# Will this change to a Trainium2 kernel pass its check?

The kernel runs 3 model parts in a row (tinystar, lstm, stablelm) on the 8 cores of one Trainium2 chip. It is written with Tile and Bass and kept as a source tree under src/, which a build step joins into one file. The check builds it, runs it in the instruction-level simulator with the race detector on, and compares the outputs with a reference. The source before the change passes.

## The change

~~~diff
--- a/src/common/norm.py
+++ b/src/common/norm.py
@@ -22,7 +22,7 @@
     nc = k.nc
     for i in range(n):
         s = source(i)
-        if i % 3 == 2:
+        if i % 2:
             nc.scalar.activation(out=out[:, i, :], in_=ps[:, s * P : (s + 1) * P], func=ACT.Identity, scale=gain[:, i : i + 1], bias=bias[:, i : i + 1])
             continue
         k.mark = nc.vector.tensor_scalar(out=out[:, i, :], in0=ps[:, s * P : (s + 1) * P], scalar1=gain[:, i : i + 1], scalar2=bias[:, i : i + 1], op0=ALU.mult, op1=ALU.add)
--- a/src/lstm/config.py
+++ b/src/lstm/config.py
@@ -3,7 +3,7 @@
 K = WIDTH // P
 ROWS = STEPS * SEQS
 SKIP = 256
-PARTS = ((0, 6), (6, 8))
+PARTS = ((0, 7), (7, 8))
 NEXT_ROWS = 128
 SOURCE_K = 6
 I, F, G, O = range(4)
--- a/src/lstm/plan.py
+++ b/src/lstm/plan.py
@@ -2,7 +2,7 @@
 from src.common.arena import Span
 from src.common.kit import BF16, CORES, F32
 from src.tinystar.config import RUN
-from src.lstm.config import GATES, K, NEXT_ROWS, P, PARTS, ROWS, SEQS, SOURCE_K, STEPS, WIDTH
+from src.lstm.config import GATES, K, NEXT_ROWS, P, ROWS, SEQS, SOURCE_K, STEPS, WIDTH
 LOAD, HAND, LAST = "t1.attend", "hand", "l7"
 def spans():
     out = [
@@ -18,11 +18,10 @@
         Span("l_xT2", [P, CORES, 2, SOURCE_K, RUN], BF16, HAND, LAST),
         Span("l_x_own", [P, ROWS], BF16, HAND, LAST),
         Span("l_next", [NEXT_ROWS, P], BF16, "l1", "l2"),
-        Span("l_y1", [SEQS, STEPS, P], BF16, HAND, LAST),
+        Span("l_y1", [SEQS, STEPS, P], BF16, HAND, "end"),
     ]
     used = ["l0", "l2"] + [f"l{min(s, STEPS - 1)}" for s in range(2, STEPS + 1)]
     out += [Span(f"l_state{s}", [P, K, SEQS], BF16, HAND, used[s]) for s in range(STEPS + 1)]
-    out += [Span("l_y1_all", [SEQS, CORES, (PARTS[1][1] - PARTS[1][0]) * P], BF16, "l7", "end")]
     out += [Span(f"l_mine{s}", [P, SEQS], BF16, HAND, LAST) for s in range(2)]
     out += [Span(f"l_cell{s}", [P, SEQS], F32, HAND, LAST) for s in range(2)]
     out += [Span(f"l_act{s}", [P, 8, SEQS], F32, HAND, LAST) for s in range(2)]
--- a/src/lstm/project.py
+++ b/src/lstm/project.py
@@ -11,16 +11,16 @@
     at, count = s * SEQS, min(SEQS, NEXT_ROWS - s * SEQS)
     if count > 0:
         nc.vector.tensor_copy(a.tile("l_next")[at : at + count, :], ps[0:count, :])
-def buffer(k):
-    return k.nc.dram_tensor("y1_first", [CORES, SEQS, (PARTS[0][1] - PARTS[0][0]) * P], BF16)[:, :, :]
+def buffer(k, part):
+    first, last = PARTS[part]
+    return k.nc.dram_tensor(f"y1_all{part}", [CORES, SEQS, (last - first) * P], BF16)[:, :, :]
 def send(k, part):
     first, last = PARTS[part]
     y1 = k.arena.tile("l_y1")[:, first:last, :].rearrange("p s n -> p (s n)")
     return k.exchange.to_first(f"y1{part}", y1)
 def store(k, part, every):
     first, last = PARTS[part]
-    order = "c p" if part == 0 else "p c"
-    view = k.outs[1].rearrange(f"(s p) (c n) -> {order} s n", p=SEQS, n=P)
+    view = k.outs[1].rearrange("(s p) (c n) -> c p s n", p=SEQS, n=P)
     def rows():
         for s in range(first, last):
             k.nc.sync.dma_start(out=view[:, :, s, :], in_=every[:, :, (s - first) * P : (s - first + 1) * P])
--- a/src/schedule.py
+++ b/src/schedule.py
@@ -6,11 +6,11 @@
 from src.lstm import load as l_load, plan as l_plan, project as l_project, start as l_start, step as l_step
 from src.lstm.config import PAIR, PARTS, STEPS
 from src.stablelm import inputs as s_inputs, load as s_load, plan as s_plan, project as s_project, qkv as s_qkv, rope, score, soft, value
-from src.stablelm.config import CHUNKS, HELD, K as K_BLOCKS, LOADS, SCORES, TURNS, VALUES
+from src.stablelm.config import CHUNKS, HELD, K as K_BLOCKS, LOADS, SCORES, TURNS
 from src.tinystar import attend, ffn, finish, load as t_load, plan as t_plan, project as t_project, qkv as t_qkv
 from src.tinystar.config import LAYERS, P, RUN
 STAGES = ["setup"] + [f"t{i}.{s}" for i in range(LAYERS) for s in ("norm", "qkv", "attend", "proj", "ffn")]
-STAGES += ["hand"] + [f"l{s}" for s in range(STEPS)] + ["svalue", "sproj", "end"]
+STAGES += ["hand"] + [f"l{s}" for s in range(STEPS)] + ["end"]
 def all_spans():
     return consts.spans("setup", "end") + warm.spans("setup", "l7") + stream.spans("setup", "t1.ffn") + t_plan.spans() + l_plan.spans() + s_plan.spans()
 WARM_NORM, WARM_EXCHANGE = 12, 12
@@ -54,38 +54,32 @@
 def lstm(k, y0, y0T, between):
     slots = {n: flat(k.arena.tile(f"l_xT{n[1]}"), 2) for n in ("x1", "x2")}
     slots |= {f"state{s}": k.arena.tile(f"l_state{s}")[:] for s in range(1, STEPS + 1)}
-    slots |= {"x3": k.arena.tile("s_x")[:], "y0": finish.buffer(k), "y10": l_project.buffer(k)}
+    slots |= {"x3": k.arena.tile("s_x")[:], "mixT": flat(k.arena.tile("s_mixT_all"), 2)}
+    slots |= {"y0": finish.buffer(k), "y2": s_project.buffer(k)} | {f"y1{n}": l_project.buffer(k, n) for n in range(len(PARTS))}
     with k.exchange.session(slots), by_hand(k, "PE", "DVE", "ACT", "POOL"):
         l_start.inputs(k, y0T)
         twice = l_start.state(k)
         l_start.own_block(k)
-        k.stream.hold(slots["x2"])
-        states = [k.arena.tile("l_state0")[:]]
+        states, banks = [k.arena.tile("l_state0")[:]], l_step.input_parts(k, 0)
         for s in range(STEPS):
-            if s % PAIR == 0:
-                banks = l_step.input_parts(k, s)
-            if s != HELD:
-                between.loads(s, None)
             if s == 2:
                 l_project.step_rows(k, 1, states[2])
                 s_inputs.gather(k)
             l_step.state_part(k, s, banks, states[s])
             mine, twice = l_step.cell(k, s, banks, twice)
             states.append(l_step.spread(k, s, mine))
-            if s == 3:
-                between.y0 = k.exchange.to_first("y0", y0[:])
+            between.sends(s, y0)
+            between.loads(s, slots["x3"] if s == HELD else None)
             if s not in (0, 2):
                 l_project.step_rows(k, s - 1, states[s])
-            if s == HELD:
-                between.loads(s, slots["x3"])
-            between.step(s)
+            between.first(s)
+            if s % PAIR == 1 and s + 1 < STEPS:
+                banks = l_step.input_parts(k, s + 1)
+            between.then(s)
             if s < 2:
                 warm.products(k, WARM_EXCHANGE, 7)
-            if s == 5:
-                finish.store(k, between.y0)
-            if s == PARTS[0][1]:
-                between.y1 = l_project.send(k, 0)
         l_project.step_rows(k, STEPS - 1, states[STEPS])
+        between.last()
 class Between:
     def __init__(self, k):
         self.k, self.raw = k, {}
@@ -104,36 +98,52 @@
     def turns(self, s):
         for chunk in TURNS.get(s, ()):
             self.turn(chunk)
-    def step(self, s):
+    def sends(self, s, y0):
+        if s == 3:
+            self.y0 = self.k.exchange.to_first("y0", y0[:])
+        if s == 5:
+            finish.store(self.k, self.y0)
+        if s == STEPS - 1:
+            self.y1 = l_project.send(self.k, 0)
+    def first(self, s):
         k = self.k
         if s == 2:
             self.hT = s_qkv.normed(k)
         if s == 3:
-            ps = s_qkv.start(k)
-            s_qkv.products(k, ps, self.hT, range(K_BLOCKS))
-            self.qkv = s_qkv.rows(k, ps)
+            self.ps = s_qkv.start(k)
+            s_qkv.products(k, self.ps, self.hT, range(K_BLOCKS))
+        if s == 5:
+            self.scores(s)
+            self.p = soft.softmax(k, score.stored(k, self.ps))
+    def then(self, s):
+        k = self.k
+        if s == 3:
+            self.qkv = s_qkv.rows(k, self.ps)
             rope.turn(k, self.qkv)
-            self.qd = score.columns(k, self.qkv)
+            self.qd, self.ps = score.columns(k, self.qkv), score.start(k)
             score.new_key(k, self.qkv)
-        if s == 4:
-            self.ps = score.start(k)
-        if s in SCORES:
-            for c in range(*SCORES[s]):
-                score.past(k, self.ps, self.qd, c)
+        self.turns(s)
+        if s in (3, 4):
+            self.scores(s)
         if s == 5:
-            self.p = soft.softmax(k, score.stored(k, self.ps))
             self.new_ps = value.new_part(k, self.qkv)
-            self.pd = value.columns(k, self.p)
+            self.pd, self.ps = value.columns(k, self.p), value.start(k)
         if s == 6:
-            self.ps = value.start(k)
-        if s in VALUES:
-            for c in range(*VALUES[s]):
+            for c in range(CHUNKS):
                 value.past(k, self.ps, self.pd, c)
-        self.turns(s)
-def stablelm(k, begun):
-    for c in range(VALUES[STEPS - 1][1], CHUNKS):
-        value.past(k, begun.ps, begun.pd, c)
-    return value.mix(k, begun.ps, begun.new_ps)
+            self.mixT = value.mix(k, self.ps, self.new_ps)
+            s_load.out_weight(k)
+        if s == 7:
+            s_project.output(k, self.mixT)
+    def scores(self, s):
+        for c in range(*SCORES[s]):
+            score.past(self.k, self.ps, self.qd, c)
+    def last(self):
+        k = self.k
+        y1 = l_project.send(k, 1)
+        s_project.store(k)
+        l_project.store(k, 0, self.y1)
+        l_project.store(k, 1, y1)
 def run(tc, ctx, kit):
     k = kit
     k.arena = Arena(tc, ctx, all_spans(), STAGES)
@@ -145,12 +155,4 @@
     s_load.vectors(k)
     score.clear(k)
     lstm(k, y0, y0T, begun)
-    last = {"y11": k.arena.tile("l_y1_all")[:], "y2": k.arena.tile("s_y2_all")[:], "mixT": flat(k.arena.tile("s_mixT_all"), 2)}
-    with k.exchange.session(last):
-        s_load.out_weight(k)
-        l_project.store(k, 0, begun.y1)
-        mixT = stablelm(k, begun)
-        y1 = l_project.send(k, 1)
-        l_project.store(k, 1, y1)
-        s_project.output(k, mixT)
 
--- a/src/stablelm/config.py
+++ b/src/stablelm/config.py
@@ -13,9 +13,8 @@
 CHUNKS = SEQS // CHUNK
 RAWS = 3
 TURN = 4
-LOADS = {2: (0, 1, 2), 3: (3, 4, 5, 6, 7, 8), 4: (9, 10, 11, 12), 5: (13,), 6: (14, 15)}
+LOADS = {2: (0, 1, 2), 3: (3, 4, 5, 6, 7, 8), 4: (9, 10, 11), 5: (12, 13), 6: (14, 15)}
 TURNS = {2: (0, 1), 3: (2, 3, 4), 4: (5, 6, 7)}
 HELD = 2
-SCORES = {4: (0, 4), 5: (4, 8)}
-VALUES = {6: (0, 4), 7: (4, 7)}
+SCORES = {3: (0, 2), 4: (2, 5), 5: (5, 8)}
 
--- a/src/stablelm/plan.py
+++ b/src/stablelm/plan.py
@@ -4,15 +4,14 @@
 from src.stablelm.config import CHUNK, CHUNKS, HALF, HEAD, HI, K, LO, LOADS, OWN, OWN_WIDTH, P, PAST, RAWS, ROT, SCORES, SEQS, TURNS
 PARAM_ROWS = 2 * K
 def spans():
-    z = "end"
     out = norm.spans("s", HALF, "l2", "l2") + params.spans("s", PARAM_ROWS, "hand", "hand", "l2")
     out += [
         Span("s_w_qkv", [P, K, 3 * OWN_WIDTH], BF16, "t0.attend", "l3"),
-        Span("s_w_o", [P, K, OWN_WIDTH], BF16, "l7", z),
+        Span("s_w_o", [P, K, OWN_WIDTH], BF16, "l6", "l7"),
         Span("s_b_qkv", [1, 3 * OWN_WIDTH], BF16, "hand", "l3"),
         Span("s_turn", [P, 2 * ROT], BF16, "hand", "l3"),
-        Span("s_x", [P, CORES, P], BF16, "hand", z),
-        Span("s_x_own", [P, OWN_WIDTH], BF16, "l2", z),
+        Span("s_x", [P, CORES, P], BF16, "hand", "l2"),
+        Span("s_x_own", [P, OWN_WIDTH], BF16, "l2", "l7"),
         Span("s_hT", [P, K, P], BF16, "l2", "l3"),
         Span("s_qkv", [P, 3 * OWN_WIDTH], F32, "l3", "l5"),
         Span("s_rot", [P, 4, 2 * OWN, ROT], F32, "l3", "l3"),
@@ -23,19 +22,18 @@
         Span("s_sT", [P, SEQS * OWN], F32, "l5", "l5"),
         Span("s_p", [P, LO, OWN, HI], BF16, "l5", "l5"),
         Span("s_e", [P, OWN, LO, HI], F32, "l5", "l5"),
-        Span("s_pd", [P, SEQS, LO, OWN], BF16, "hand", "svalue"),
+        Span("s_pd", [P, SEQS, LO, OWN], BF16, "hand", "l6"),
         Span("s_pv", [P, OWN_WIDTH], BF16, "l5", "l5"),
-        Span("s_mixT", [P, 2, P], BF16, "svalue", "svalue"),
-        Span("s_mix_half", [P, 2, P], F32, "svalue", "svalue"),
-        Span("s_odd", [HEAD, SEQS, OWN], F32, "svalue", "svalue"),
-        Span("s_mixT_all", [P, CORES, 2, P], BF16, "l7", z),
-        Span("s_y2", [P, OWN_WIDTH], BF16, "sproj", z),
-        Span("s_y2_all", [P, CORES, OWN_WIDTH], BF16, "l7", z),
+        Span("s_mixT", [P, 2, P], BF16, "l6", "l6"),
+        Span("s_mix_half", [P, 2, P], F32, "l6", "l6"),
+        Span("s_odd", [HEAD, SEQS, OWN], F32, "l6", "l6"),
+        Span("s_mixT_all", [P, CORES, 2, P], BF16, "hand", "l7"),
+        Span("s_y2", [P, OWN_WIDTH], BF16, "l7", "end"),
     ]
     turned = {c: f"l{s}" for s, chunks in TURNS.items() for c in chunks}
     come = {c: f"l{s}" for s, chunks in LOADS.items() for c in chunks}
     out += [Span(f"s_k{i}", [P, CHUNK, LO * HEAD], BF16, turned[i], "l4" if i < SCORES[4][1] else "l5") for i in range(CHUNKS)]
     out += [Span(f"s_raw{i}", [P, CHUNK, LO * HEAD], BF16, come[i], "l4") for i in range(RAWS)]
-    out += [Span(f"s_v{i}", [P, CHUNK, LO * HEAD], BF16, come[CHUNKS + i], "svalue") for i in range(CHUNKS)]
+    out += [Span(f"s_v{i}", [P, CHUNK, LO * HEAD], BF16, come[CHUNKS + i], "l6") for i in range(CHUNKS)]
     return out
 
--- a/src/stablelm/project.py
+++ b/src/stablelm/project.py
@@ -1,5 +1,7 @@
-from src.common.kit import ALU
-from src.stablelm.config import K, OWN_WIDTH, P
+from src.common.kit import ALU, BF16, CORES
+from src.stablelm.config import K, OWN_WIDTH, P, SEQS
+def buffer(k):
+    return k.nc.dram_tensor("y2_all", [CORES, SEQS, OWN_WIDTH], BF16)[:, :, :]
 def output(k, mixT):
     nc, a = k.nc, k.arena
     ps, w = a.bank(4, [P, OWN_WIDTH]), a.tile("s_w_o")
@@ -7,6 +9,8 @@
         nc.tensor.matmul(ps[:], lhsT=mixT[:, i // 2, i % 2, :], rhs=w[:, i, :], start=i == 0, stop=i == K - 1)
     mine = a.tile("s_y2")
     nc.vector.tensor_tensor(out=mine[:], in0=ps[:], in1=a.tile("s_x_own")[:], op=ALU.add)
-    every = k.exchange.to_first("y2", mine[:])
-    k.exchange.on_first(lambda: nc.sync.dma_start(out=k.outs[2], in_=every.rearrange("p c f -> p (c f)")))
+    k.y2 = k.exchange.to_first("y2", mine[:])
+def store(k):
+    view = k.outs[2].rearrange("b (c n) -> c b n", c=CORES)
+    k.exchange.on_first(lambda: k.nc.sync.dma_start(out=view, in_=k.y2))
 
~~~

## Review

The change merges two exchange sessions into one, moves several StableLM spans to earlier stages and reorders the LSTM step loop. What does the present src/schedule.py hold, with its stages and loop?

~~~text
$ cat -n src/schedule.py | sed -n '1,80p'
1	from src.common import consts, stream, warm
2	from src.common.arena import Arena
3	from src.common.exchange import Exchange
4	from src.common.order import by_hand
5	from src.common.stream import Stream
6	from src.lstm import load as l_load, plan as l_plan, project as l_project, start as l_start, step as l_step
7	from src.lstm.config import PAIR, PARTS, STEPS
8	from src.stablelm import inputs as s_inputs, load as s_load, plan as s_plan, project as s_project, qkv as s_qkv, rope, score, soft, value
9	from src.stablelm.config import CHUNKS, HELD, K as K_BLOCKS, LOADS, SCORES, TURNS, VALUES
10	from src.tinystar import attend, ffn, finish, load as t_load, plan as t_plan, project as t_project, qkv as t_qkv
11	from src.tinystar.config import LAYERS, P, RUN
12	STAGES = ["setup"] + [f"t{i}.{s}" for i in range(LAYERS) for s in ("norm", "qkv", "attend", "proj", "ffn")]
13	STAGES += ["hand"] + [f"l{s}" for s in range(STEPS)] + ["svalue", "sproj", "end"]
14	def all_spans():
15	    return consts.spans("setup", "end") + warm.spans("setup", "l7") + stream.spans("setup", "t1.ffn") + t_plan.spans() + l_plan.spans() + s_plan.spans()
16	WARM_NORM, WARM_EXCHANGE = 12, 12
17	def flat(tile, lead):
18	    names = " ".join("abc"[: len(tile.shape) - lead])
19	    return tile[:].rearrange(f"p r {names} -> p r ({names})") if len(tile.shape) > 3 else tile[:]
20	def tinystar(k):
21	    x_in = t_load.tokens(k)
22	    t_load.norms(k)
23	    t_load.weights(k, 0, "kv")
24	    k.stream.hold(x_in[P - RUN :])
25	    t_load.weights(k, 0, "q")
26	    t_load.vectors(k)
27	    with k.exchange.session({f"kv{i}": k.arena.tile(f"t_kv_all{i}")[:] for i in range(LAYERS)}):
28	        for layer in range(LAYERS):
29	            hT = t_qkv.normed(k, layer, 0, 7, x_in if layer == 0 else None)
30	            every = t_qkv.keys_values(k, layer, hT)
31	            if layer == 0:
32	                t_load.mask(k)
33	                t_load.blanks(k)
34	            k.stream.hold(every)
35	            for part in ("o", "up", "down"):
36	                t_load.weights(k, layer, part)
37	            if layer == 0:
38	                s_load.weights(k)
39	                for part in ("kv", "q"):
40	                    t_load.weights(k, 1, part)
41	            else:
42	                l_load.weights(k)
43	            qz, out = t_qkv.queries(k, layer, hT)
44	            warm.products(k, WARM_EXCHANGE, 6, out)
45	            keys, values = t_qkv.spread(k, every)
46	            mixT = attend.attend(k, qz, keys, values)
47	            out = t_project.attention_out(k, layer, mixT)
48	            warm.products(k, WARM_NORM, 4, out)
49	            hT = t_qkv.normed(k, layer, 1, 5)
50	            out = ffn.ffn(k, layer, hT)
51	            if layer + 1 < LAYERS:
52	                warm.products(k, WARM_NORM, 4, out)
53	    return finish.rounded(k)
54	def lstm(k, y0, y0T, between):
55	    slots = {n: flat(k.arena.tile(f"l_xT{n[1]}"), 2) for n in ("x1", "x2")}
56	    slots |= {f"state{s}": k.arena.tile(f"l_state{s}")[:] for s in range(1, STEPS + 1)}
57	    slots |= {"x3": k.arena.tile("s_x")[:], "y0": finish.buffer(k), "y10": l_project.buffer(k)}
58	    with k.exchange.session(slots), by_hand(k, "PE", "DVE", "ACT", "POOL"):
59	        l_start.inputs(k, y0T)
60	        twice = l_start.state(k)
61	        l_start.own_block(k)
62	        k.stream.hold(slots["x2"])
63	        states = [k.arena.tile("l_state0")[:]]
64	        for s in range(STEPS):
65	            if s % PAIR == 0:
66	                banks = l_step.input_parts(k, s)
67	            if s != HELD:
68	                between.loads(s, None)
69	            if s == 2:
70	                l_project.step_rows(k, 1, states[2])
71	                s_inputs.gather(k)
72	            l_step.state_part(k, s, banks, states[s])
73	            mine, twice = l_step.cell(k, s, banks, twice)
74	            states.append(l_step.spread(k, s, mine))
75	            if s == 3:
76	                between.y0 = k.exchange.to_first("y0", y0[:])
77	            if s not in (0, 2):
78	                l_project.step_rows(k, s - 1, states[s])
79	            if s == HELD:
80	                between.loads(s, slots["x3"])
~~~

The change adds y11, y2 and mixT to the session of the states, where y10 already stands. How does src/common/exchange.py order sends, arrivals and buffers?

~~~text
$ cat -n src/common/exchange.py | sed -n '1,80p'
1	from contextlib import contextmanager
2	from concourse.bass import MemoryType
3	from concourse.libnrt import CoreAddress, get_dma_mask_from_physical
4	from concourse.replica_groups import logical_to_physical_core_id
5	from src.common.kit import CORES
6	from src.common.order import ENGINES
7	ARMS = 128
8	GROUPS = [list(range(CORES))]
9	class Exchange:
10	    def __init__(self, k):
11	        self.k, self.cc, self.slots = k, None, {}
12	    @contextmanager
13	    def session(self, slots):
14	        with self.k.tc.collective(replica_groups=GROUPS, shared_outs=list(slots.values()), sems=len(slots)) as cc:
15	            self.cc, self.slots = cc, {n: (ap, sem) for (n, ap), sem in zip(slots.items(), cc.sems)}
16	            yield
17	        self.cc, self.slots = None, {}
18	    def gather(self, name, mine, pattern="R p f -> S p R f"):
19	        out, sem = self.slots[name]
20	        inc = self.cc.remote_dma_broadcast_einops(out, mine, remote_sem=sem, repeat=pattern)
21	        self.cc.wait_inc(sem, inc, acquire=[out])
22	        return out
23	    def to_first(self, name, mine):
24	        out, sem = self.slots[name]
25	        self.k.nc.scalar.dma_start(out=slot(out, 0), in_=mine)
26	        arrived = sum(bin(route(r, r)[1]).count("1") for r in range(1, CORES))
27	        for arm in self.k.tc.SwitchCoreId([ENGINES["POOL"]], n=ARMS):
28	            rank = arm.logical % CORES
29	            if rank:
30	                first, mask = route(arm.logical, rank)
31	                self.cc.remote_dma(slot(out, rank), mine, remote_sem=sem, pid=first.pnc, routing_id=first.rid, dma_engine_mask=mask)
32	            else:
33	                self.cc.wait_inc(sem, arrived, acquire=[out])
34	        return out
35	    def on_first(self, store):
36	        with self.k.tc.issue_after(self.k.stream.last):
37	            for arm in self.k.tc.SwitchCoreId([ENGINES["SP"]], n=ARMS):
38	                if arm.logical % CORES == 0:
39	                    store()
40	def slot(buffer, rank):
41	    return buffer[:, rank] if buffer.space == MemoryType.SB else buffer[rank]
42	def route(logical, rank):
43	    here, there = logical_to_physical_core_id(logical, 0), logical_to_physical_core_id(logical - rank, 0)
44	    return CoreAddress.from_physical(there), get_dma_mask_from_physical(here, there)
~~~

exchange.py showed one semaphore per slot and, at lines 40-41, SBUF buffers indexed by rank on their second axis and other buffers on their first. Spans move from svalue to l6 and from sproj to l7, so bytes may be shared anew. How does src/common/arena.py place spans and refuse overlaps?

~~~text
$ cat -n src/common/arena.py | sed -n '1,80p'
1	import random
2	import concourse.bass as bass
3	from concourse import mybir
4	SBUF_LIMIT = 192 * 1024
5	BANK_BYTES = 2048
6	ALIGN = 64
7	WIDTH = {mybir.dt.float32: 4, mybir.dt.int32: 4, mybir.dt.uint32: 4, mybir.dt.bfloat16: 2}
8	def per_partition(shape, dtype):
9	    n = WIDTH[dtype]
10	    for d in shape[1:]:
11	        n *= d
12	    return n
13	class Span:
14	    def __init__(self, name, shape, dtype, first, last, at=None):
15	        self.name, self.shape, self.dtype = name, list(shape), dtype
16	        self.first, self.last, self.at = first, last, at
17	        self.bytes = -(-per_partition(shape, dtype) // ALIGN) * ALIGN
18	def lay(order, live):
19	    done, found = [], {}
20	    for s in order:
21	        a, b = live[s.name]
22	        at = s.at or 0
23	        for lo, hi in sorted((found[o.name], found[o.name] + o.bytes) for o in done if live[o.name][0] <= b and a <= live[o.name][1]):
24	            if at + s.bytes <= lo:
25	                break
26	            assert s.at is None or hi <= at, f"{s.name} is pinned on used bytes"
27	            at = max(at, hi)
28	        found[s.name] = at
29	        done.append(s)
30	    return found, max(found[s.name] + s.bytes for s in order)
31	def place(spans, stages):
32	    index = {s: i for i, s in enumerate(stages)}
33	    live = {s.name: (index[s.first], index[s.last]) for s in spans}
34	    shake, best = random.Random(1), None
35	    for n in range(400):
36	        weight = {s.name: s.bytes * shake.uniform(1 - n / 400, 1) for s in spans}
37	        found, top = lay(sorted(spans, key=lambda s: (s.at is None, -weight[s.name], live[s.name][0])), live)
38	        best = min(best or (top, found), (top, found), key=lambda x: x[0])
39	        if best[0] <= SBUF_LIMIT:
40	            return best[1]
41	    raise AssertionError(f"the plan takes {best[0]} bytes of a partition, {SBUF_LIMIT} are there")
42	class Arena:
43	    def __init__(self, tc, ctx, spans, stages):
44	        assert len({s.name for s in spans}) == len(spans), "two spans share a name"
45	        self.spans = {s.name: s for s in spans}
46	        self.offsets = place(spans, stages)
47	        self.sbuf = ctx.enter_context(tc.tile_pool(name="arena", bufs=1))
48	        self.psum = ctx.enter_context(tc.tile_pool(name="banks", bufs=1, space=bass.MemoryType.PSUM))
49	        self.made, self.count = {}, 0
50	    def tile(self, name):
51	        if name not in self.made:
52	            s = self.spans[name]
53	            self.made[name] = self.sbuf.tile(s.shape, s.dtype, name=name, tag=name, offset=self.offsets[name])
54	        return self.made[name]
55	    def fresh(self, name, shape=None, dtype=None):
56	        s = self.spans[name]
57	        self.count += 1
58	        shape, dtype = shape or s.shape, dtype or s.dtype
59	        assert per_partition(shape, dtype) <= s.bytes, f"{name}: {shape} does not fit"
60	        label = f"{name}_{self.count}"
61	        return self.sbuf.tile(list(shape), dtype, name=label, tag=label, offset=self.offsets[name])
62	    def bank(self, number, shape, dtype=mybir.dt.float32):
63	        self.count += 1
64	        n = per_partition(shape, dtype)
65	        assert number * BANK_BYTES + n <= 8 * BANK_BYTES
66	        label = f"bank{number}_{self.count}"
67	        return self.psum.tile(list(shape), dtype, name=label, tag=label, offset=number * BANK_BYTES)
~~~

The lines of arena.py show that spans with overlapping stage ranges never share bytes, and tile() at lines 50-54 makes a tile once, at first use. The change makes columns 0 to 6 of l_y1 part 0 and column 7 part 1, and sends part 0 at stage 7 and part 1 after the loop. How does src/lstm/project.py write l_y1 and the store views?

~~~text
$ cat -n src/lstm/project.py | sed -n '1,40p'
1	from src.common.kit import BF16, CORES
2	from src.lstm.config import K, NEXT_ROWS, P, PARTS, SEQS
3	def step_rows(k, s, state):
4	    nc, a = k.nc, k.arena
5	    ps = a.bank(3, [SEQS, P])
6	    nc.tensor.matmul(ps[:], lhsT=k.consts.ones[:, :SEQS], rhs=a.tile("l_b_o")[:], start=True, stop=False)
7	    nc.tensor.matmul(ps[:], lhsT=a.tile("l_x_own")[:, s * SEQS : (s + 1) * SEQS], rhs=k.consts.ident[:], start=False, stop=False)
8	    for i in range(K):
9	        nc.tensor.matmul(ps[:], lhsT=state[:, i, :], rhs=a.tile("l_w_o")[:, i, :], start=False, stop=i == K - 1)
10	    nc.vector.tensor_copy(a.tile("l_y1")[:, s, :], ps[:])
11	    at, count = s * SEQS, min(SEQS, NEXT_ROWS - s * SEQS)
12	    if count > 0:
13	        nc.vector.tensor_copy(a.tile("l_next")[at : at + count, :], ps[0:count, :])
14	def buffer(k):
15	    return k.nc.dram_tensor("y1_first", [CORES, SEQS, (PARTS[0][1] - PARTS[0][0]) * P], BF16)[:, :, :]
16	def send(k, part):
17	    first, last = PARTS[part]
18	    y1 = k.arena.tile("l_y1")[:, first:last, :].rearrange("p s n -> p (s n)")
19	    return k.exchange.to_first(f"y1{part}", y1)
20	def store(k, part, every):
21	    first, last = PARTS[part]
22	    order = "c p" if part == 0 else "p c"
23	    view = k.outs[1].rearrange(f"(s p) (c n) -> {order} s n", p=SEQS, n=P)
24	    def rows():
25	        for s in range(first, last):
26	            k.nc.sync.dma_start(out=view[:, :, s, :], in_=every[:, :, (s - first) * P : (s - first + 1) * P])
27	    k.exchange.on_first(rows)
~~~

project.py line 10 writes l_y1 column s, and the new loop calls sends(s), hence send(k, 0) over columns 0 to 6, before step_rows(k, s - 1) for the same s. Column 6 may be unwritten at that send. Is STEPS 8, and what sizes does src/lstm/config.py give?

~~~text
$ cat -n src/lstm/config.py | sed -n '1,30p'
1	P = 128
2	STEPS, SEQS, WIDTH, GATES = 8, 96, 1024, 4
3	K = WIDTH // P
4	ROWS = STEPS * SEQS
5	SKIP = 256
6	PARTS = ((0, 6), (6, 8))
7	NEXT_ROWS = 128
8	SOURCE_K = 6
9	I, F, G, O = range(4)
10	BANKS = ((G, I), (F,), (O,))
11	PAIR = 2
~~~

STEPS is 8. A second hazard is that the arena no longer fits, since s_mixT_all now lives from hand and s_w_o from l6, which would stop the build first. What sizes does src/stablelm/config.py give for the caches and chunks?

~~~text
$ cat -n src/stablelm/config.py | sed -n '1,30p'
1	P = 128
2	SEQS, WIDTH, HEADS, HEAD, PAST = 128, 2048, 32, 64, 128
3	HALF = WIDTH // 2
4	K, KHALF = WIDTH // P, HALF // P
5	OWN = HEADS // 8
6	OWN_WIDTH = OWN * HEAD
7	LO = 4
8	HI = PAST // LO
9	PAIR = HEAD // 2
10	ROT = 8
11	SCALE, EPS = 0.125, 1e-6
12	CHUNK = 16
13	CHUNKS = SEQS // CHUNK
14	RAWS = 3
15	TURN = 4
16	LOADS = {2: (0, 1, 2), 3: (3, 4, 5, 6, 7, 8), 4: (9, 10, 11, 12), 5: (13,), 6: (14, 15)}
17	TURNS = {2: (0, 1), 3: (2, 3, 4), 4: (5, 6, 7)}
18	HELD = 2
19	SCORES = {4: (0, 4), 5: (4, 8)}
20	VALUES = {6: (0, 4), 7: (4, 7)}
~~~

The sizes of the StableLM spans that the change does not print are still needed for the byte sum per stage. What spans does src/stablelm/plan.py hold in full, and between which stages?

~~~text
$ cat -n src/stablelm/plan.py | sed -n '1,45p'
1	from src.common import norm, params
2	from src.common.arena import Span
3	from src.common.kit import BF16, CORES, F32
4	from src.stablelm.config import CHUNK, CHUNKS, HALF, HEAD, HI, K, LO, LOADS, OWN, OWN_WIDTH, P, PAST, RAWS, ROT, SCORES, SEQS, TURNS
5	PARAM_ROWS = 2 * K
6	def spans():
7	    z = "end"
8	    out = norm.spans("s", HALF, "l2", "l2") + params.spans("s", PARAM_ROWS, "hand", "hand", "l2")
9	    out += [
10	        Span("s_w_qkv", [P, K, 3 * OWN_WIDTH], BF16, "t0.attend", "l3"),
11	        Span("s_w_o", [P, K, OWN_WIDTH], BF16, "l7", z),
12	        Span("s_b_qkv", [1, 3 * OWN_WIDTH], BF16, "hand", "l3"),
13	        Span("s_turn", [P, 2 * ROT], BF16, "hand", "l3"),
14	        Span("s_x", [P, CORES, P], BF16, "hand", z),
15	        Span("s_x_own", [P, OWN_WIDTH], BF16, "l2", z),
16	        Span("s_hT", [P, K, P], BF16, "l2", "l3"),
17	        Span("s_qkv", [P, 3 * OWN_WIDTH], F32, "l3", "l5"),
18	        Span("s_rot", [P, 4, 2 * OWN, ROT], F32, "l3", "l3"),
19	        Span("s_q", [P, OWN_WIDTH], BF16, "l3", "l3"),
20	        Span("s_prod", [P, OWN_WIDTH], F32, "l3", "l3"),
21	        Span("s_qd", [P, SEQS, 2, OWN], BF16, "hand", "l5"),
22	        Span("s_new", [P, 8, OWN], F32, "l3", "l5"),
23	        Span("s_sT", [P, SEQS * OWN], F32, "l5", "l5"),
24	        Span("s_p", [P, LO, OWN, HI], BF16, "l5", "l5"),
25	        Span("s_e", [P, OWN, LO, HI], F32, "l5", "l5"),
26	        Span("s_pd", [P, SEQS, LO, OWN], BF16, "hand", "svalue"),
27	        Span("s_pv", [P, OWN_WIDTH], BF16, "l5", "l5"),
28	        Span("s_mixT", [P, 2, P], BF16, "svalue", "svalue"),
29	        Span("s_mix_half", [P, 2, P], F32, "svalue", "svalue"),
30	        Span("s_odd", [HEAD, SEQS, OWN], F32, "svalue", "svalue"),
31	        Span("s_mixT_all", [P, CORES, 2, P], BF16, "l7", z),
32	        Span("s_y2", [P, OWN_WIDTH], BF16, "sproj", z),
33	        Span("s_y2_all", [P, CORES, OWN_WIDTH], BF16, "l7", z),
34	    ]
35	    turned = {c: f"l{s}" for s, chunks in TURNS.items() for c in chunks}
36	    come = {c: f"l{s}" for s, chunks in LOADS.items() for c in chunks}
37	    out += [Span(f"s_k{i}", [P, CHUNK, LO * HEAD], BF16, turned[i], "l4" if i < SCORES[4][1] else "l5") for i in range(CHUNKS)]
38	    out += [Span(f"s_raw{i}", [P, CHUNK, LO * HEAD], BF16, come[i], "l4") for i in range(RAWS)]
39	    out += [Span(f"s_v{i}", [P, CHUNK, LO * HEAD], BF16, come[CHUNKS + i], "svalue") for i in range(CHUNKS)]
40	    return out
~~~

Whether l_y1 is written by any other line before the send decides the hazard on column 6. Which lines across the whole of src/ name l_y1, l_next, step_rows or l_project.send?

~~~text
$ grep -rnE 'l_y1|l_next|step_rows|l_project\.send|def send' src
src/schedule.py:70:                l_project.step_rows(k, 1, states[2])
src/schedule.py:78:                l_project.step_rows(k, s - 1, states[s])
src/schedule.py:87:                between.y1 = l_project.send(k, 0)
src/schedule.py:88:        l_project.step_rows(k, STEPS - 1, states[STEPS])
src/schedule.py:148:    last = {"y11": k.arena.tile("l_y1_all")[:], "y2": k.arena.tile("s_y2_all")[:], "mixT": flat(k.arena.tile("s_mixT_all"), 2)}
src/schedule.py:153:        y1 = l_project.send(k, 1)
src/lstm/project.py:3:def step_rows(k, s, state):
src/lstm/project.py:10:    nc.vector.tensor_copy(a.tile("l_y1")[:, s, :], ps[:])
src/lstm/project.py:13:        nc.vector.tensor_copy(a.tile("l_next")[at : at + count, :], ps[0:count, :])
src/lstm/project.py:16:def send(k, part):
src/lstm/project.py:18:    y1 = k.arena.tile("l_y1")[:, first:last, :].rearrange("p s n -> p (s n)")
src/lstm/plan.py:20:        Span("l_next", [NEXT_ROWS, P], BF16, "l1", "l2"),
src/lstm/plan.py:21:        Span("l_y1", [SEQS, STEPS, P], BF16, HAND, LAST),
src/lstm/plan.py:25:    out += [Span("l_y1_all", [SEQS, CORES, (PARTS[1][1] - PARTS[1][0]) * P], BF16, "l7", "end")]
src/stablelm/inputs.py:5:    every = k.exchange.gather("x3", k.arena.tile("l_next")[:])
~~~

The grep over src/ shows project.py line 10 as the one writer of l_y1, so send(k, 0) at stage 7 precedes the write of column 6. The span of s_x now ends at l2, and its readers outside the session setup decide that hazard. Which lines in src/ name s_x, s_x_own, x3, k.mark, s_mixT_all or s_y2?

~~~text
$ grep -rnE 's_x|x3|\.mark|s_mixT_all|s_y2|behind\(' src
src/schedule.py:57:    slots |= {"x3": k.arena.tile("s_x")[:], "y0": finish.buffer(k), "y10": l_project.buffer(k)}
src/schedule.py:80:                between.loads(s, slots["x3"])
src/schedule.py:148:    last = {"y11": k.arena.tile("l_y1_all")[:], "y2": k.arena.tile("s_y2_all")[:], "mixT": flat(k.arena.tile("s_mixT_all"), 2)}
src/common/norm.py:28:        k.mark = nc.vector.tensor_scalar(out=out[:, i, :], in0=ps[:, s * P : (s + 1) * P], scalar1=gain[:, i : i + 1], scalar2=bias[:, i : i + 1], op0=ALU.mult, op1=ALU.add)
src/common/stream.py:26:            behind(k, section, self.last, "stream order")
src/common/order.py:5:def behind(k, later, earlier, why):
src/stablelm/inputs.py:5:    every = k.exchange.gather("x3", k.arena.tile("l_next")[:])
src/stablelm/inputs.py:8:    k.nc.sync.dma_start(out=k.arena.tile("s_x_own")[:], in_=src.rearrange("p c f -> p (c f)"))
src/stablelm/project.py:8:    mine = a.tile("s_y2")
src/stablelm/project.py:9:    nc.vector.tensor_tensor(out=mine[:], in0=ps[:], in1=a.tile("s_x_own")[:], op=ALU.add)
src/stablelm/plan.py:14:        Span("s_x", [P, CORES, P], BF16, "hand", z),
src/stablelm/plan.py:15:        Span("s_x_own", [P, OWN_WIDTH], BF16, "l2", z),
src/stablelm/plan.py:31:        Span("s_mixT_all", [P, CORES, 2, P], BF16, "l7", z),
src/stablelm/plan.py:32:        Span("s_y2", [P, OWN_WIDTH], BF16, "sproj", z),
src/stablelm/plan.py:33:        Span("s_y2_all", [P, CORES, OWN_WIDTH], BF16, "l7", z),
src/stablelm/qkv.py:7:    unit = norm.centre(k, "s", a.tile("s_x")[:].rearrange("p c f -> p (c f)"), HALF, EPS, 512)
~~~

The grep shows no reader of s_x past stage 2. Which library lines say what a read of a tile region without a writer raises?

~~~text
$ grep -rnE 'without (a |any )?(prior |earlier )?writ|no (prior |earlier )?(write|writer)|another tensor|reads? of (un|memory|freed|SBUF)|Read of|last written by|different tensor' lib/concourse
(library or docs, not printed)
~~~

The library grep pointed to bass_interp_rust.pyi line 462 for a rule on unwritten bytes. Does that rule cover DMA reads too?

~~~text
$ cat -n lib/concourse/bass_interp_rust.pyi | sed -n '440,475p'
(library or docs, not printed)
~~~

With check_uninitialized_reads on, which is its default, the stub has a read raise if its bytes were not written yet or were last written by way of a different tensor; the lines read do not mention DMA. Does the check stop on l_y1 column 6?

## Verdict

1. The change makes PARTS ((0, 7), (7, 8)), merges two sessions into one and moves send(k, 0) from the end of stage 6 into Between.sends at stage 7.
2. Before: the send of columns 0 to 5 (project.py line 18) stood after step_rows(k, 5, states[6]) at schedule.py line 78, firing at s == PARTS[0][1], which was 6.
3. Now at s = 7 = STEPS - 1, sends(s, y0) stands before step_rows(k, 6, states[7]). The grep over src/ shows project.py line 10 as the one writer of l_y1. Columns 0 to 5 are written by then; column 6 is not, yet the slice 0:7 is read by exchange.py line 25 on ACT and line 31 by remote DMA.
4. The simulator stub (bass_interp_rust.pyi lines 461-463) says that, with check_uninitialized_reads on (its default), a read of bytes not written yet, or last written by way of a different tensor, raises. The risk that weighs most therefore likely fires.
5. Memory: at l4 the value tiles fall from five to four of 8192 bytes, s_mixT_all adds 4096 and s_x frees 2048; a fit is likely, not proven.
6. s_x has no reader found after stage 2. k.mark has no reader in src/.
7. Sixteen session semaphores remain open, weighed as minor.

Forecast: bad read.

## The check

~~~text
tile_stack_tinystar_lstm_stablelm.py: 39 modules, 1236 lines
E   concourse.bass_interp.WorkerFailure: Worker process crashed during simulation: 1 (exit code 1), 2 (exit code 1), 3 (exit code 1), 4 (exit code 1), 5 (exit code 1), 6 (exit code 1), 7 (exit code 1)
E   Worker 1 raised RuntimeError: Attempt to read data for sbuf tensor l_y1_2154 (id: 188) accessed memory that's potentially conflicting with
E     - t_vT_129_1259 (debug: Some(OpDebugInfo(OpDebugInfoData { op_name: None, tensorizer_id: None, filename: Some("tile_stack_tinystar_lstm_stablelm.py"), lineno: Some(80), bass_funcname: Some("common_arena__Arena.fresh"), kernel_name: Some("test_tile_stack_tinystar_lstm_stablelm:timed_kernel"), 
E    [len(self.mem_ids) = 250]
E   caused by RuntimeError: in instruction I-3615: OpDebugInfo(OpDebugInfoData { op_name: None, tensorizer_id: None, filename: Some("tile_stack_tinystar_lstm_stablelm.py"), lineno: Some(121), bass_funcname: Some("common_exchange__Exchange.to_first"), kernel_name: Some("test_tile_stack_tinystar_lstm_stablelm:timed_kernel"), 
E   (The other workers' errors are in this exception's `raised`, and on stderr.)
1 failed
~~~

## Finding the cause

The run stopped in Exchange.to_first on l_y1 against bytes of t_vT, a bad read as named. What do the changed lines of src/schedule.py look like around the loop, sends and first, and which step of the loop stands before the send at stage 7?

~~~text
$ cat -n src/schedule.py | sed -n '54,125p'
54	def lstm(k, y0, y0T, between):
55	    slots = {n: flat(k.arena.tile(f"l_xT{n[1]}"), 2) for n in ("x1", "x2")}
56	    slots |= {f"state{s}": k.arena.tile(f"l_state{s}")[:] for s in range(1, STEPS + 1)}
57	    slots |= {"x3": k.arena.tile("s_x")[:], "mixT": flat(k.arena.tile("s_mixT_all"), 2)}
58	    slots |= {"y0": finish.buffer(k), "y2": s_project.buffer(k)} | {f"y1{n}": l_project.buffer(k, n) for n in range(len(PARTS))}
59	    with k.exchange.session(slots), by_hand(k, "PE", "DVE", "ACT", "POOL"):
60	        l_start.inputs(k, y0T)
61	        twice = l_start.state(k)
62	        l_start.own_block(k)
63	        states, banks = [k.arena.tile("l_state0")[:]], l_step.input_parts(k, 0)
64	        for s in range(STEPS):
65	            if s == 2:
66	                l_project.step_rows(k, 1, states[2])
67	                s_inputs.gather(k)
68	            l_step.state_part(k, s, banks, states[s])
69	            mine, twice = l_step.cell(k, s, banks, twice)
70	            states.append(l_step.spread(k, s, mine))
71	            between.sends(s, y0)
72	            between.loads(s, slots["x3"] if s == HELD else None)
73	            if s not in (0, 2):
74	                l_project.step_rows(k, s - 1, states[s])
75	            between.first(s)
76	            if s % PAIR == 1 and s + 1 < STEPS:
77	                banks = l_step.input_parts(k, s + 1)
78	            between.then(s)
79	            if s < 2:
80	                warm.products(k, WARM_EXCHANGE, 7)
81	        l_project.step_rows(k, STEPS - 1, states[STEPS])
82	        between.last()
83	class Between:
84	    def __init__(self, k):
85	        self.k, self.raw = k, {}
86	    def load(self, chunk):
87	        if chunk < CHUNKS:
88	            self.raw[chunk] = s_load.keys(self.k, chunk)
89	        else:
90	            s_load.values(self.k, chunk - CHUNKS)
91	    def turn(self, chunk):
92	        s_load.turn(self.k, chunk, self.raw.pop(chunk))
93	    def loads(self, s, arrived):
94	        if arrived is not None:
95	            self.k.stream.hold(arrived)
96	        for chunk in LOADS.get(s, ()):
97	            self.load(chunk)
98	    def turns(self, s):
99	        for chunk in TURNS.get(s, ()):
100	            self.turn(chunk)
101	    def sends(self, s, y0):
102	        if s == 3:
103	            self.y0 = self.k.exchange.to_first("y0", y0[:])
104	        if s == 5:
105	            finish.store(self.k, self.y0)
106	        if s == STEPS - 1:
107	            self.y1 = l_project.send(self.k, 0)
108	    def first(self, s):
109	        k = self.k
110	        if s == 2:
111	            self.hT = s_qkv.normed(k)
112	        if s == 3:
113	            self.ps = s_qkv.start(k)
114	            s_qkv.products(k, self.ps, self.hT, range(K_BLOCKS))
115	        if s == 5:
116	            self.scores(s)
117	            self.p = soft.softmax(k, score.stored(k, self.ps))
118	    def then(self, s):
119	        k = self.k
120	        if s == 3:
121	            self.qkv = s_qkv.rows(k, self.ps)
122	            rope.turn(k, self.qkv)
123	            self.qd, self.ps = score.columns(k, self.qkv), score.start(k)
124	            score.new_key(k, self.qkv)
125	        self.turns(s)
~~~

Whether the failing tensor and instruction agree with the send of part 0 should be checked on the full output as well. Which lines of check.log name l_y1 or to_first?

~~~text
$ grep -rnE 'l_y1|to_first|potentially|RuntimeError|uninit' check.log
17:RuntimeError: in instruction I-3619: OpDebugInfo(OpDebugInfoData { op_name: None, tensorizer_id: None, filename: Some("tile_stack_tinystar_lstm_stablelm.py"), lineno: Some(127), bass_funcname: Some("common_exchange__Exchange.to_first"), kernel_name: Some("test_tile_stack_tinystar_l
33:RuntimeError: Attempt to read data for sbuf tensor l_y1_2154 (id: 188) accessed memory that's potentially conflicting with
37:RuntimeError: in instruction I-3615: OpDebugInfo(OpDebugInfoData { op_name: None, tensorizer_id: None, filename: Some("tile_stack_tinystar_lstm_stablelm.py"), lineno: Some(121), bass_funcname: Some("common_exchange__Exchange.to_first"), kernel_name: Some("test_tile_stack_tinystar_l
53:RuntimeError: Attempt to read data for sbuf tensor l_y1_2154 (id: 188) accessed memory that's potentially conflicting with
57:RuntimeError: in instruction I-3622: OpDebugInfo(OpDebugInfoData { op_name: None, tensorizer_id: None, filename: Some("tile_stack_tinystar_lstm_stablelm.py"), lineno: Some(127), bass_funcname: Some("common_exchange__Exchange.to_first"), kernel_name: Some("test_tile_stack_tinystar_l
73:RuntimeError: Attempt to read data for sbuf tensor l_y1_2154 (id: 188) accessed memory that's potentially conflicting with
77:RuntimeError: in instruction I-3617: OpDebugInfo(OpDebugInfoData { op_name: None, tensorizer_id: None, filename: Some("tile_stack_tinystar_lstm_stablelm.py"), lineno: Some(127), bass_funcname: Some("common_exchange__Exchange.to_first"), kernel_name: Some("test_tile_stack_tinystar_l
93:RuntimeError: Attempt to read data for sbuf tensor l_y1_2154 (id: 188) accessed memory that's potentially conflicting with
97:RuntimeError: in instruction I-3620: OpDebugInfo(OpDebugInfoData { op_name: None, tensorizer_id: None, filename: Some("tile_stack_tinystar_lstm_stablelm.py"), lineno: Some(127), bass_funcname: Some("common_exchange__Exchange.to_first"), kernel_name: Some("test_tile_stack_tinystar_l
113:RuntimeError: Attempt to read data for sbuf tensor l_y1_2154 (id: 188) accessed memory that's potentially conflicting with
117:RuntimeError: in instruction I-3623: OpDebugInfo(OpDebugInfoData { op_name: None, tensorizer_id: None, filename: Some("tile_stack_tinystar_lstm_stablelm.py"), lineno: Some(127), bass_funcname: Some("common_exchange__Exchange.to_first"), kernel_name: Some("test_tile_stack_tinystar_
133:RuntimeError: Attempt to read data for sbuf tensor l_y1_2154 (id: 188) accessed memory that's potentially conflicting with
[cut]
~~~

The printed matches, which are cut and name no worker, show l_y1 and Exchange.to_first again and again, and the source lines show sends(s, y0) at line 71 ahead of step_rows at line 74, which answers the question on order. Does the kernel pass once part 0 of y1 is sent after column 6 is written?

The message names a read of l_y1 in Exchange.to_first that meets bytes last written through t_vT. PARTS is now ((0, 7), (7, 8)), so send(k, 0) reads columns 0 to 6. At s = 7 the loop runs between.sends(s, y0) at schedule.py line 71, whose lines 106-107 send part 0, before step_rows(k, 6, states[7]) at lines 73-74. step_rows is the writer of l_y1 (project.py line 10), so column 6 still holds the bytes of t_vT. The new line 71, set ahead of the projection, together with the seventh column in PARTS, set off the fault. Moving that one send into first(s), which follows the projection at line 75, puts the write before the read.

~~~diff
--- a/src/schedule.py
+++ b/src/schedule.py
@@ -103,10 +103,10 @@
             self.y0 = self.k.exchange.to_first("y0", y0[:])
         if s == 5:
             finish.store(self.k, self.y0)
-        if s == STEPS - 1:
-            self.y1 = l_project.send(self.k, 0)
     def first(self, s):
         k = self.k
+        if s == STEPS - 1:
+            self.y1 = l_project.send(k, 0)
         if s == 2:
             self.hT = s_qkv.normed(k)
         if s == 3:
~~~

The kernel likely passes: the send of part 0 then follows step_rows(6), so Tile can order the read of l_y1 column 6 behind its write on every core. The sixteen semaphores of the session no longer look like a risk, since that run got past the build.

~~~text
tile_stack_tinystar_lstm_stablelm.py: 39 modules, 1236 lines
Relative error of output 0 in the simulator: 4.514e-03
Relative error of output 1 in the simulator: 4.790e-03
Relative error of output 2 in the simulator: 5.901e-03
1 passed
~~~

The fix was run again with one part left out at a time (lines of the changed kernel):
- src/schedule.py:106: needed; without it: E   concourse.bass_interp.WorkerFailure: Worker process crashed during simulation: 1 (exit code 1), 2 (exit code 1), 3 (exit code 1), 4 (exit code 1), 5 (exit code 1), 7 (exit code 1), 8 (exit code 1)
- src/schedule.py:110: needed; without it: E   AttributeError: 'schedule__Between' object has no attribute 'y1'. Did you mean: 'y0'?

## Why

In the changed src/schedule.py, stage 7 calls between.sends, which sends part 0 of y1, before step_rows(k, 6, states[7]). PARTS now gives that part columns 0 to 6 of l_y1, and step_rows in src/lstm/project.py writes column s. The send that reads column 6 was therefore emitted before the write of that column. The run stopped in Exchange.to_first: on worker 1 the read of l_y1 met bytes potentially conflicting with t_vT. The message names no column; column 6 follows from the source. Moving just that send into Between.first, after step_rows, made the check pass, with PARTS and the merged session kept. In these versions, sending part 0 of l_y1 after the step_rows call for its last column held, while sending it before that call failed.

Read before the verdict: src/schedule.py:1-80, src/common/exchange.py:1-80, src/common/arena.py:1-80, src/lstm/project.py:1-40, src/lstm/config.py:1-30, src/stablelm/config.py:1-30, src/stablelm/plan.py:1-45, lib/concourse/bass_interp_rust.pyi:440-475.
